# Will this change to a Trainium2 kernel pass its check?

The kernel runs 3 model parts in a row (vith, stable3, phimoe) on the 8 cores of one Trainium2 chip. It is written with Tile and Bass and kept as a source tree under src/, which a build step joins into one file. The check builds it, runs it in the instruction-level simulator with the race detector on, and compares the outputs with a reference. The source before the change passes.

## The change

~~~diff
--- a/src/phimoe/load.py
+++ b/src/phimoe/load.py
@@ -6,11 +6,11 @@
     return [Load(w, *((w[:, :, n * c.FF:(n + 1) * c.FF], rows_of(env.ins["phimoe_" + name][e, :, :])) for n, name in enumerate(("w_gate", "w_up"))))]
 def down(env):
     env.w_down3, loads = {}, []
-    rows = [env.ins["phimoe_w_down"][e, :, :].rearrange("(j m) d -> m j d", m=c.FT) for e in range(c.EXPERTS)]
+    rows = [env.ins["phimoe_w_down"][e, :, :].rearrange("(j m) d -> j m d", m=c.FT) for e in range(c.EXPERTS)]
     for n in range(4):
         for e in range(c.EXPERTS):
             w = env.w_down3[e, n] = env.place("phimoe.w_down", 4 * e + n)
-            loads.append(Load(w, *((w[64 * (m % 2):64 * (m % 2) + 64, m // 2, :], rows[e][m, :, n * 512:(n + 1) * 512]) for m in range(c.FT))))
+            loads.append(Load(w, *((w[64 * odd:64 * odd + 64, 0:4 - odd, :], rows[e][:, odd::2, n * 512:(n + 1) * 512]) for odd in range(2))))
     return loads
 def gates(env):
     g = env.gates = env.place("phimoe.gates")
--- a/src/schedule.py
+++ b/src/schedule.py
@@ -19,7 +19,7 @@
     env.arena = Arena(sbuf, psum, bufs, SBUF_BYTES)
     print("arena peak", env.arena.peak)
     env.stream, env.rank0, env.moves = Stream(env), Rank0(env), {}
-    env.x1, env.x1_parts, env.h2T_all, env.hidT, env.got, env.y0, env.got_mix, env.got3, env.w_in = {}, {}, {}, {}, {}, {}, {}, {}, {}
+    env.x1, env.x1_parts, env.h2T_all, env.hidT, env.got, env.y0, env.got_mix, env.got3, env.w_in, env.mixT = ({} for _ in range(10))
     with tc.manual_schedule(engines={PE, ACT, DVE, POOL}):
         begin(env)
         vith(env)
@@ -50,14 +50,13 @@
         ln2.clear(env, g)
     bias = fold.Bias(env, (attend.MIX, 0, 1)).steps()
     attn.run(env, bias[0:5])
-    for g in c.GROUPS:
-        oproj.begin(env, g)
+    oproj.begin(env, c.Z)
     for n in range(3):
         oproj.piece(env, c.Z, n)
+    oproj.begin(env, c.R)
     h2 = ln2.normalize(env, c.Z)
     oproj.piece(env, c.R, 0)
     ln2.turned(env, c.Z, h2)
-    down.open_exchanges(env, c.Z)
     ln2.keep(env, c.Z)
     oproj.piece(env, c.R, 1)
     oproj.piece(env, c.R, 2)
@@ -65,13 +64,15 @@
     for step in bias[5:]:
         step()
     warm.pe(env, 10, 2)
-    up.run(env, c.Z, [lambda: ln2.turned(env, c.R, h2), lambda: ln2.keep(env, c.R)], fold.weight_steps(env),
+    weights = fold.weight_steps(env)
+    up.run(env, c.Z, [lambda: ln2.turned(env, c.R, h2), lambda: ln2.keep(env, c.R)], weights[0:6],
            lambda last: env.stream.start(moe_load.up(env, 0), after=last))
+    down.open_exchanges(env, c.Z)
     lm_hand.open_exchanges(env)
     down.open_exchanges(env, c.R)
     layer.begin(env)
     sums = reduce.Reduce(env, c.Z, (0, 1, 2))
-    down.run(env, c.Z, [lambda m=m: sums.begin(m) for m in range(3)])
+    down.run(env, c.Z, [lambda m=m: sums.begin(m) for m in range(3)], weights[6:])
     up.run(env, c.R)
     moe.prepare(env)
     for m in range(3):
--- a/src/stable3/fold.py
+++ b/src/stable3/fold.py
@@ -3,7 +3,6 @@
 from src.common.env import F32
 from src.stable3 import config as c
 OP = mybir.AluOpType
-ACT = mybir.ActivationFunctionType
 STRIP = 32
 def columns(env):
     b = env.b_cols = env.place("stable3.b_cols")
@@ -30,6 +29,6 @@
     return [lambda k=k: _weight(env, k) for k in range(c.KT)]
 def _weight(env, k):
     lo, hi, gain = env.w_lo[:, :, k, :], env.w_hi[:, :, k, :], env.consts.column
-    env.nc.scalar.activation(lo, lo, ACT.Copy, scale=gain("stable3_g_a", k))
+    env.nc.vector.tensor_scalar_mul(lo, lo, gain("stable3_g_a", k))
     env.nc.vector.scalar_tensor_tensor(lo, hi, gain("stable3_g_a", c.KT + k), lo, op0=OP.mult, op1=OP.add)
 
--- a/src/vith/attn.py
+++ b/src/vith/attn.py
@@ -1,5 +1,5 @@
 from concourse import mybir
-from src.common import attend, mm, turn
+from src.common import attend, mm
 from src.common.env import BF16
 from src.common.exchange import Exchange
 from src.vith import config as c
@@ -37,29 +37,18 @@
         attend.weights(env, env.pT[self.g][:, first:first + n, j, :], ps[:], c.SCALE)
 class Mix:
     def __init__(self, env, g):
-        self.env, self.g, self.rows = env, g, {}
-        self.sendA, self.sendB = env.place(g.buf("mixA")), env.place(g.buf("mixB"))
+        self.env, self.g, self.rows = env, g, env.place(g.buf("mix"))
     def values(self, n):
         env, pT = self.env, self.env.pT[self.g]
-        ps = env.bank((attend.MIX, attend.SCORES[0])[n % 2], [128, c.HEADS, c.HD + 1], name="mix")
+        ps = env.bank((attend.MIX, *attend.SCORES[0:1], attend.SCORES[1])[n % 3], [128, c.HEADS, c.HD + 1], name="mix")
         for h in range(c.HEADS):
             mm.group(env, ps[:, h, :], [(pT[:, h, j, n * 128:(n + 1) * 128], env.v[:, j, h, :]) for j in range(c.TILES)])
-        rows = self.rows[n] = env.place("vith.mix", n % 3)
-        attend.divide(env, rows[:].rearrange("p (h e) -> p h e", h=c.HEADS), ps[:], c.HEADS, c.HD)
-    def turn(self, n):
-        env, rows = self.env, self.rows[n]
-        pA, pB = (env.bank(attend.SCORES[1] + x, [128, 128], BF16, "mixT") for x in range(2))
-        turn.block(env, pA[:], rows[:, 0:128])
-        turn.block(env, pB[0:32, :], rows[:, 128:160])
-        own = slice(16 * n, 16 * n + 16)
-        mm.copy(env, "act", self.sendA[:, :, own], pA[:].rearrange("p (s b) -> p s b", b=16))
-        mm.copy(env, "dve", self.sendB[:, :, own], pB[0:32, :].rearrange("p (s b) -> p s b", b=16))
+        attend.divide(env, self.rows[:, n, :].rearrange("p (h e) -> p h e", h=c.HEADS), ps[:], c.HEADS, c.HD)
     def send(self):
-        self.env.moves[self.g, "mix"].send(("rearrange", self.sendA, "R p S j -> S p R j", {}),
-                                           ("rearrange", self.sendB, "R (x b) S j -> S (R b) x j", {"b": 16}))
+        self.env.moves[self.g, "mix"].scatter(self.rows, "R (S b) i f -> S (i b) R f", b=16)
 def open_exchange(env, g):
-    env.got_mix[g] = env.place(g.buf("gotA")), env.place(g.buf("gotB"))
-    env.moves[g, "mix"] = Exchange(env, *env.got_mix[g])
+    env.got_mix[g] = env.place(g.buf("got_mix"))
+    env.moves[g, "mix"] = Exchange(env, env.got_mix[g])
 def run(env, fillers):
     env.pT = {}
     z0, z1, r = Unit(env, c.Z, (0,)), Unit(env, c.Z, (1,)), Unit(env, c.R, (0, 1))
@@ -76,19 +65,16 @@
     z.values(0)
     r.rows()
     z.values(1)
-    for n in range(4):
+    back[0]()
+    z.values(2)
+    back[1]()
+    z.values(3)
+    z.send()
+    for n in range(2, 6):
         back[n]()
-        z.turn(n)
-        if n < 2:
-            z.values(n + 2)
-    z.send()
-    back[4]()
-    back[5]()
     mm.load_table(env, ACT.Gelu_apprx_tanh)
     m = Mix(env, c.R)
     m.values(0)
     m.values(1)
-    m.turn(0)
-    m.turn(1)
     m.send()
 
--- a/src/vith/down.py
+++ b/src/vith/down.py
@@ -6,13 +6,16 @@
     env.got[g] = [env.place(g.buf("got"), m) for m in range(3)]
     for m, (_, width) in enumerate(c.cuts()):
         env.moves[g, "down", m] = Exchange(env, env.got[g][m][:, :, 0:width])
-def run(env, g, between=()):
+def run(env, g, between=(), fillers=()):
+    fillers = list(fillers)
     for m, (at, width) in enumerate(c.cuts()):
         part = env.place(g.buf("part"), m)
         for n in range(g.tiles):
             ps = env.bank(BANKS[(g.tiles * m + n) % 3], [128, width], name="down")
             mm.group(env, ps[:], [(env.hidT[g][:, f, n * 128:(n + 1) * 128], env.w_down[:, f, at:at + width]) for f in range(c.FT)])
             mm.copy(env, "act" if n % 2 else "dve", part[:, n, 0:width], ps[:])
+            if fillers:
+                fillers.pop(0)()
         env.moves[g, "down", m].scatter(part[:, :, 0:width], "R (S b) i d -> S (R b) i d", b=16)
         if m < len(between):
             between[m]()
--- a/src/vith/load.py
+++ b/src/vith/load.py
@@ -10,13 +10,11 @@
     loads.insert(3, Load(b, *((b[:, n * 160:(n + 1) * 160], env.ins["vith_b_" + x][:].unsqueeze(0)) for n, x in enumerate("qkv"))))
     return loads
 def rest(env):
-    w_o = env.ins["vith_w_o"][:, :].rearrange("(r f) d -> r f d", r=8)
-    A, B = env.w_oA, env.w_oB = env.place("vith.w_oA"), env.place("vith.w_oB")
+    w_o = env.w_o = env.place("vith.w_o")
     env.b_o, env.b_down = env.place("vith.b_o"), env.place("vith.b_down")
     env.w_up, env.w_down = env.place("vith.w_up"), env.place("vith.w_down")
     return [
-        Load(A, (A[:], w_o[:, 0:128, :].rearrange("r p d -> p r d"))),
-        Load(B, *((B[16 * r:16 * r + 16, :, :], w_o[r, 128:160, :].rearrange("(x b) d -> b x d", b=16)) for r in range(8))),
+        Load(w_o, (w_o[:], rows_of(env.ins["vith_w_o"]))),
         Load(env.b_o, (env.b_o[:], env.ins["vith_b_o"][:].unsqueeze(0))),
         Load(env.b_down, (env.b_down[:], env.ins["vith_b_down"][:].partition_broadcast(64))),
         Load(env.w_up, (env.w_up[:], rows_of(env.ins["vith_w_up"]))),
--- a/src/vith/oproj.py
+++ b/src/vith/oproj.py
@@ -1,13 +1,21 @@
+from src.common import mm, turn
+from src.common.env import BF16
 from src.vith import config as c
 def begin(env, g):
+    mixT, got = env.place(g.buf("mixT")), env.got_mix[g][:].rearrange("t r f -> t (r f)")
+    for half in range(2):
+        n = c.KT // 2
+        ps = env.bank(6 + half, [128, n, g.own], BF16, "mixT")
+        for k in range(n):
+            turn.block(env, ps[:, k, :], turn.features(got, c.KT, half * n + k))
+        mm.copy(env, "act" if half else "dve", mixT[:, half * n:half * n + n, :], ps[:])
+    env.mixT[g] = mixT
     env.x1[g] = [env.bank((0 if g is c.Z else 3) + n, [g.own, width], name="x1") for n, (_, width) in enumerate(c.cuts())]
 def piece(env, g, n):
-    nc, (gotA, gotB), (at, width) = env.nc, env.got_mix[g], c.cuts()[n]
+    nc, (at, width) = env.nc, c.cuts()[n]
     out, cols = env.x1[g][n][:], slice(at, at + width)
     nc.tensor.matmul(out, env.consts.ones[0:1, 0:g.own], env.b_o[:, cols], start=True, stop=False)
     nc.tensor.matmul(out, env.consts.ident[0:g.own, 0:g.own], env.x_own[g][:, cols], start=False, stop=False)
-    for r in range(8):
-        nc.tensor.matmul(out, gotA[:, r, :], env.w_oA[:, r, cols], start=False, stop=False)
-    for x in range(2):
-        nc.tensor.matmul(out, gotB[:, x, :], env.w_oB[:, x, cols], start=False, stop=x == 1)
+    for k in range(c.KT):
+        nc.tensor.matmul(out, env.mixT[g][:, k, :], env.w_o[:, k, cols], start=False, stop=k == c.KT - 1)
 
--- a/src/vith/plan.py
+++ b/src/vith/plan.py
@@ -10,9 +10,7 @@
     Buf("vith.qk", (P, 320), BF16, "vith.qkv", "vith.qkv", 3),
     Buf("vith.v", (P, c.TILES, c.HEADS, c.HD + 1), BF16, "vith.qkv", "vith.attn.r"),
     Buf("vith.qkT", (P, 4, c.TOKENS), BF16, "start", "vith.attn.r"),
-    Buf("vith.mix", (P, 160), BF16, "vith.attn.z", "vith.attn.r", 3),
-    Buf("vith.w_oA", (P, 8, c.DIM), BF16, "start", "vith.oproj.r"),
-    Buf("vith.w_oB", (P, 2, c.DIM), BF16, "start", "vith.oproj.r"),
+    Buf("vith.w_o", (P, c.KT, c.DIM), BF16, "start", "vith.oproj.r"),
     Buf("vith.b_o", (1, c.DIM), BF16, "start", "vith.oproj.r"),
     Buf("vith.b_down", (64, c.DIM), BF16, "start", "vith.up.z"),
     Buf("vith.w_up", (P, c.KT, c.FF), BF16, "start", "vith.up.r"),
@@ -25,10 +23,9 @@
     turned = at("ln2") if g is c.Z else "vith.up.z"
     return (
         Buf(g.buf("pT"), (P, c.HEADS, c.TILES, g.tokens), BF16, "vith.attn.z", at("attn")),
-        Buf(g.buf("mixA"), (P, 8, g.own), BF16, at("attn"), at("oproj")),
-        Buf(g.buf("mixB"), (32, 8, g.own), BF16, at("attn"), at("oproj")),
-        Buf(g.buf("gotA"), (P, 8, g.own), BF16, "start", at("oproj")),
-        Buf(g.buf("gotB"), (P, 2, g.own), BF16, "start", at("oproj")),
+        Buf(g.buf("mix"), (P, g.tiles, 160), BF16, at("attn"), at("oproj")),
+        Buf(g.buf("got_mix"), (g.own, 8, 160), BF16, "start", at("oproj")),
+        Buf(g.buf("mixT"), (P, c.KT, g.own), BF16, at("oproj"), at("oproj")),
         Buf(g.buf("x_own"), (g.own, c.DIM), BF16, "start", at("oproj")),
         Buf(g.buf("x1_hi"), (P, c.DIM), BF16, "vith.attn.z", at("reduce")),
         Buf(g.buf("x1_lo"), (P, c.DIM), BF16, "vith.attn.z", at("reduce")),
~~~

## Review

The diff moves oproj.begin, down.open_exchanges and the fold steps inside src/schedule.py, and gives oproj.begin PSUM banks 6 and 7. This look, at the hunks of that file, asks in what order the phases are emitted and what stands between the moved calls.

~~~text
$ cat -n src/schedule.py | sed -n '1,80p'
1	import concourse.bass as bass
2	from concourse import mybir
3	from src.common import attend, consts, warm
4	from src.common.arena import Arena
5	from src.common.consts import Consts
6	from src.common.rank0 import Rank0
7	from src.common.stream import Stream
8	from src.phimoe import config as mc, hand as moe_hand, layer as moe, load as moe_load, plan as moe_plan, route
9	from src.stable3 import fold, hand as lm_hand, layer, load as lm_load, oproj as lm_oproj, plan as lm_plan, reduce as lm_reduce
10	from src.vith import attn, config as c, down, front, ln2, load, oproj, plan, reduce, up
11	PE, ACT, DVE, POOL = (getattr(mybir.EngineType, name) for name in ("PE", "Activation", "DVE", "Pool"))
12	SBUF_BYTES = 205 * 1024
13	def run(env, stack):
14	    tc, nc = env.tc, env.nc
15	    bufs = consts.BUFFERS + warm.BUFFERS + plan.BUFFERS + lm_plan.BUFFERS + moe_plan.BUFFERS
16	    sbuf = stack.enter_context(tc.tile_pool(name="arena", bufs=1))
17	    psum = stack.enter_context(tc.tile_pool(name="banks", bufs=1, space=bass.MemoryType.PSUM))
18	    env.small = stack.enter_context(tc.tile_pool(name="small", bufs=4))
19	    env.arena = Arena(sbuf, psum, bufs, SBUF_BYTES)
20	    print("arena peak", env.arena.peak)
21	    env.stream, env.rank0, env.moves = Stream(env), Rank0(env), {}
22	    env.x1, env.x1_parts, env.h2T_all, env.hidT, env.got, env.y0, env.got_mix, env.got3, env.w_in = {}, {}, {}, {}, {}, {}, {}, {}, {}
23	    with tc.manual_schedule(engines={PE, ACT, DVE, POOL}):
24	        begin(env)
25	        vith(env)
26	        stable3(env)
27	        phimoe(env)
28	def begin(env):
29	    env.consts = k = Consts(env)
30	    warm.begin(env)
31	    env.stream.start([k.columns_load(0)] + load.first(env) + [k.columns_load(1)] + lm_load.qkv(env) + load.rest(env) + lm_load.rest(env)
32	                     + moe_load.gates(env))
33	    load.own_rows(env)
34	    env.qkT = env.place("vith.qkT")
35	    attend.pad(env, env.qkT, 2)
36	    k.make_columns(0)
37	    warm.pe(env, 22, 7)
38	    front.begin(env)
39	def constants(env):
40	    env.consts.rest()
41	    env.consts.make_columns(1)
42	    fold.columns(env)
43	    for g in c.GROUPS:
44	        attn.open_exchange(env, g)
45	    route.constants(env)
46	def vith(env):
47	    front.run(env, constants)
48	    for g in c.GROUPS:
49	        ln2.open_exchanges(env, g)
50	        ln2.clear(env, g)
51	    bias = fold.Bias(env, (attend.MIX, 0, 1)).steps()
52	    attn.run(env, bias[0:5])
53	    for g in c.GROUPS:
54	        oproj.begin(env, g)
55	    for n in range(3):
56	        oproj.piece(env, c.Z, n)
57	    h2 = ln2.normalize(env, c.Z)
58	    oproj.piece(env, c.R, 0)
59	    ln2.turned(env, c.Z, h2)
60	    down.open_exchanges(env, c.Z)
61	    ln2.keep(env, c.Z)
62	    oproj.piece(env, c.R, 1)
63	    oproj.piece(env, c.R, 2)
64	    h2 = ln2.normalize(env, c.R)
65	    for step in bias[5:]:
66	        step()
67	    warm.pe(env, 10, 2)
68	    up.run(env, c.Z, [lambda: ln2.turned(env, c.R, h2), lambda: ln2.keep(env, c.R)], fold.weight_steps(env),
69	           lambda last: env.stream.start(moe_load.up(env, 0), after=last))
70	    lm_hand.open_exchanges(env)
71	    down.open_exchanges(env, c.R)
72	    layer.begin(env)
73	    sums = reduce.Reduce(env, c.Z, (0, 1, 2))
74	    down.run(env, c.Z, [lambda m=m: sums.begin(m) for m in range(3)])
75	    up.run(env, c.R)
76	    moe.prepare(env)
77	    for m in range(3):
78	        sums.finish(m)
79	    warm.pe(env, 8, 3)
80	    lm_hand.run(env, env.y0[c.Z][0:c.Z.own, :], (6, 7))
~~~

Against that file, the diff moves down.open_exchanges for Z from line 60 to after the up.run call of lines 68 and 69, and opens the PSUM tiles x1 of R later. From the plan hunks of the diff, this look asks which phases exist and which tiles live while mix, got_mix and mixT do.

~~~text
$ cat -n src/vith/plan.py | sed -n '1,60p'
1	from src.common.arena import Buf
2	from src.common.env import BF16, P
3	from src.vith import config as c
4	ONCE = (
5	    Buf("vith.x", (P, c.DIM), BF16, "start", "vith.qkv", 6),
6	    Buf("vith.xn", (P, c.DIM), BF16, "vith.qkv", "vith.qkv", 4),
7	    Buf("vith.hT", (P, c.KT, c.TOKENS), BF16, "vith.qkv", "vith.qkv"),
8	    Buf("vith.w_qkv", (P, 3, c.KT, 160), BF16, "start", "vith.qkv"),
9	    Buf("vith.b_qkv", (1, c.QKV), BF16, "start", "vith.qkv"),
10	    Buf("vith.qk", (P, 320), BF16, "vith.qkv", "vith.qkv", 3),
11	    Buf("vith.v", (P, c.TILES, c.HEADS, c.HD + 1), BF16, "vith.qkv", "vith.attn.r"),
12	    Buf("vith.qkT", (P, 4, c.TOKENS), BF16, "start", "vith.attn.r"),
13	    Buf("vith.mix", (P, 160), BF16, "vith.attn.z", "vith.attn.r", 3),
14	    Buf("vith.w_oA", (P, 8, c.DIM), BF16, "start", "vith.oproj.r"),
15	    Buf("vith.w_oB", (P, 2, c.DIM), BF16, "start", "vith.oproj.r"),
16	    Buf("vith.b_o", (1, c.DIM), BF16, "start", "vith.oproj.r"),
17	    Buf("vith.b_down", (64, c.DIM), BF16, "start", "vith.up.z"),
18	    Buf("vith.w_up", (P, c.KT, c.FF), BF16, "start", "vith.up.r"),
19	    Buf("vith.w_down", (P, c.FT, c.DIM), BF16, "start", "vith.down.r"),
20	)
21	def _group(g):
22	    def at(stage):
23	        return "stable3.qkv" if (stage, g) == ("reduce", c.R) else f"vith.{stage}.{g.name}"
24	    last = "stable3.reduce" if g is c.Z else "phimoe.hand"
25	    turned = at("ln2") if g is c.Z else "vith.up.z"
26	    return (
27	        Buf(g.buf("pT"), (P, c.HEADS, c.TILES, g.tokens), BF16, "vith.attn.z", at("attn")),
28	        Buf(g.buf("mixA"), (P, 8, g.own), BF16, at("attn"), at("oproj")),
29	        Buf(g.buf("mixB"), (32, 8, g.own), BF16, at("attn"), at("oproj")),
30	        Buf(g.buf("gotA"), (P, 8, g.own), BF16, "start", at("oproj")),
31	        Buf(g.buf("gotB"), (P, 2, g.own), BF16, "start", at("oproj")),
32	        Buf(g.buf("x_own"), (g.own, c.DIM), BF16, "start", at("oproj")),
33	        Buf(g.buf("x1_hi"), (P, c.DIM), BF16, "vith.attn.z", at("reduce")),
34	        Buf(g.buf("x1_lo"), (P, c.DIM), BF16, "vith.attn.z", at("reduce")),
35	        Buf(g.buf("h2"), (g.own, c.DIM), BF16, at("ln2"), turned),
36	        Buf(g.buf("h2T"), (P, c.KT // 2, g.own), BF16, at("ln2"), turned, 2),
37	        Buf(g.buf("h2T_all"), (P, 8, c.KT // 2, g.own), BF16, "vith.attn.z", at("up"), 2),
38	        Buf(g.buf("hidT"), (P, c.FT, g.tokens), BF16, at("up"), at("down")),
39	        Buf(g.buf("part"), (P, g.tiles, 512), BF16, at("down"), at("reduce"), 3),
40	        Buf(g.buf("got"), (P, g.tiles, 512), BF16, "vith.ln2.z", at("reduce"), 3),
41	        Buf(g.buf("y0"), (P, c.DIM), BF16, "vith.ln2.r", last),
42	    )
43	BUFFERS = ONCE + _group(c.Z) + _group(c.R)
~~~

The plan lines gave the lifetimes: gotA, gotB from start to oproj, h2T_all from vith.attn.z, got from vith.ln2.z, all named by phase. Following the import of Buf on line 1, this look asks how src/common/arena.py places a tile and hands memory to a later tile.

~~~text
$ cat -n src/common/arena.py | sed -n '1,75p'
1	import random
2	from dataclasses import dataclass
3	from concourse import mybir
4	from src.common import clock
5	BANK = 2048
6	GRAIN = 64
7	@dataclass(frozen=True)
8	class Buf:
9	    name: str
10	    shape: tuple
11	    dtype: object
12	    first: str
13	    last: str
14	    copies: int = 1
15	    @property
16	    def bytes(self):
17	        n = mybir.dt.size(self.dtype)
18	        for d in self.shape[1:]:
19	            n *= d
20	        return -(-n // GRAIN) * GRAIN
21	    @property
22	    def life(self):
23	        return clock.at(self.first), clock.at(self.last)
24	def _fit(bufs):
25	    placed, offsets = [], {}
26	    for b in bufs:
27	        size, (lo, hi) = b.bytes * b.copies, b.life
28	        assert lo <= hi, f"{b.name}: lives backwards"
29	        at = 0
30	        for o, n in sorted((o, n) for o, n, (s, e) in placed if s <= hi and lo <= e):
31	            if at + size <= o:
32	                break
33	            at = max(at, o + n)
34	        placed.append((at, size, (lo, hi)))
35	        offsets[b.name] = at
36	    return offsets, max(o + n for o, n, _ in placed)
37	def solve(bufs, limit):
38	    rng = random.Random(1)
39	    by_size = sorted(bufs, key=lambda b: (-b.bytes * b.copies, b.name))
40	    best = _fit(by_size)
41	    for _ in range(400):
42	        if best[1] <= limit:
43	            break
44	        best = min(best, _fit(sorted(by_size, key=lambda b: -b.bytes * b.copies * rng.uniform(0.5, 2))), key=lambda f: f[1])
45	    assert best[1] <= limit, f"the buffers need {best[1]} bytes of {limit}"
46	    return best
47	class Arena:
48	    def __init__(self, sbuf, psum, bufs, limit):
49	        self.sbuf, self.psum = sbuf, psum
50	        self.bufs = {b.name: b for b in bufs}
51	        assert len(self.bufs) == len(bufs), "two buffers of one name"
52	        self.offsets, self.peak = solve(bufs, limit)
53	        self.count = 0
54	    def place(self, name, copy=0):
55	        b = self.bufs[name]
56	        assert 0 <= copy < b.copies
57	        self.count += 1
58	        label = f"{name.replace('.', '_')}_{self.count}"
59	        return self.sbuf.tile(list(b.shape), b.dtype, name=label, tag=label, offset=self.offsets[name] + copy * b.bytes)
60	    def bank(self, first, shape, dtype, name="ps"):
61	        self.count += 1
62	        label = f"{name}_{self.count}"
63	        return self.psum.tile(list(shape), dtype, name=label, tag=label, offset=first * BANK)
~~~

arena.py answered: offsets come from lifetimes inclusive of both phases, and the limit assertion on line 45 applies to all buffers, while banks are placed at first times 2048. Following clock.at on line 23, this look asks in which order src/common/clock.py ranks the phases, as the moved calls may fall outside a lifetime.

~~~text
$ cat -n src/common/clock.py | sed -n '1,40p'
1	STAGES = (
2	    "start",
3	    "vith.qkv", "vith.attn.z", "vith.attn.r",
4	    "vith.oproj.z", "vith.ln2.z", "vith.oproj.r", "vith.ln2.r",
5	    "vith.up.z", "vith.down.z", "vith.up.r", "vith.reduce.z", "stable3.hand", "vith.down.r",
6	    "stable3.qkv", "stable3.first", "stable3.attn", "phimoe.hand",
7	    "phimoe.up", "stable3.reduce", "phimoe.down", "phimoe.reduce",
8	    "end",
9	)
10	def at(stage):
11	    return STAGES.index(stage)
~~~

arena.py handed each tile a fixed offset. From the Exchange import in the src/vith/attn.py hunk and the moved down.open_exchanges, this look asks what src/common/exchange.py does at opening, in scatter and in send, and which semaphores it uses.

~~~text
$ cat -n src/common/exchange.py | sed -n '1,70p'
1	import concourse.bass as bass
2	from src.common.env import CORES
3	GROUPS = [list(range(CORES))]
4	def whole(x):
5	    return x if isinstance(x, bass.AP) else x[:]
6	class Exchange:
7	    count = 0
8	    def __init__(self, env, *dsts):
9	        self.env, self.dsts = env, [whole(d) for d in dsts]
10	        Exchange.count += 1
11	        with env.tc.collective(replica_groups=GROUPS, shared_outs=self.dsts, sems=1, stream=f"exchange{Exchange.count}") as self.cc:
12	            (self.sem,) = self.cc.sems
13	            self.cc.wait_entry_barrier(synchronizes=self.dsts)
14	    def send(self, *moves):
15	        total = 0
16	        for dst, (kind, src, pattern, sizes) in zip(self.dsts, moves, strict=True):
17	            total += self.cc.remote_dma_broadcast_einops(dst, whole(src), remote_sem=self.sem, sizes=sizes, **{kind: pattern})
18	        self.cc.wait_inc(self.sem, total, acquire=self.dsts)
19	    def gather(self, src, pattern, **sizes):
20	        self.send(("repeat", src, pattern, sizes))
21	    def scatter(self, src, pattern, **sizes):
22	        self.send(("rearrange", src, pattern, sizes))
~~~

clock.py ranks vith.oproj.z, vith.ln2.z, vith.oproj.r; exchange.py opens with an entry barrier, and send ends in a cc.wait_inc on the exchange's semaphore with acquire=self.dsts. In the changed schedule oproj.begin for R writes mixT before ln2.normalize for Z, so mixT of R, declared vith.oproj.r, may share bytes with h2 or h2T of Z. When does ln2.normalize place and write h2?

~~~text
$ cat -n src/vith/ln2.py | sed -n '1,60p'
1	from src.common import mm, norm, turn
2	from src.common.env import BF16
3	from src.common.exchange import Exchange
4	from src.vith import config as c
5	def normalize(env, g):
6	    mean, rstd = norm.stats_of(env, [[x[:] for x in env.x1[g]]], c.EPS)
7	    h2 = env.place(g.buf("h2"))
8	    shift = norm.shift_of(env, mean, rstd)
9	    for n, (at, width) in enumerate(c.cuts()):
10	        out, x = h2[:, at:at + width], env.x1[g][n][:]
11	        if n == 0:
12	            norm.apply(env, "act", out, x, rstd, shift)
13	        else:
14	            norm.normalize(env, out, x, mean, rstd)
15	    return h2
16	def open_exchanges(env, g):
17	    env.h2T_all[g] = [env.place(g.buf("h2T_all"), x) for x in range(2)]
18	    for x in range(2):
19	        env.moves[g, "h2T", x] = Exchange(env, env.h2T_all[g][x])
20	def turned(env, g, h2):
21	    n = c.KT // 2
22	    for x in range(2):
23	        h2T = env.place(g.buf("h2T"), x)
24	        ps = [env.bank(bank, [128, n, g.own], BF16, "h2T") for bank in (6 if g is c.Z else 2, 7)]
25	        for k in range(n):
26	            turn.block(env, ps[k % 2][:, k, :], turn.features(h2, c.KT, n * x + k))
27	        for k in range(n):
28	            norm.gain_bias(env, "act" if k % 2 else "dve", h2T[:, k, :], ps[k % 2][:, k, :],
29	                           env.consts.column("vith_g_m", n * x + k), env.consts.column("vith_b_m", n * x + k))
30	        env.moves[g, "h2T", x].gather(h2T, "R p k j -> S p R k j")
31	def keep(env, g):
32	    hi, lo = env.x1_parts[g]
33	    for n, (at, width) in enumerate(c.cuts()):
34	        cols = (slice(0, g.own), slice(at, at + width))
35	        mm.copy(env, "act", hi[cols], env.x1[g][n][:])
36	        env.nc.vector.tensor_sub(lo[cols], env.x1[g][n][:], hi[cols])
37	    own = slice(0, g.own)
38	    env.nc.vector.tensor_add(lo[own, :], lo[own, :], env.b_down[own, :])
39	def clear(env, g):
40	    env.x1_parts[g] = env.place(g.buf("x1_hi")), env.place(g.buf("x1_lo"))
41	    for part in env.x1_parts[g]:
42	        for row in (32, 64):
43	            if row >= g.own:
44	                env.nc.gpsimd.memset(part[row:row * 2, :], 0.0)
~~~

ln2.py places h2 of Z at line 7 and writes it through lines 9 to 14, while mixT of R would still be wanted by oproj.piece for R at schedule.py lines 58, 62 and 63. Whether they share bytes depends on the first fit in arena.py over every Buf. Which buffers outside vith are live around vith.oproj.r?

~~~text
$ grep -rnE 'Buf\(([^"g]|"[^v])|BUFFERS =' src
src/stable3/plan.py:4:BUFFERS = (
src/stable3/plan.py:5:    Buf("stable3.w_lo", (P, 3, c.KT, c.WIDTH), BF16, "start", "stable3.first"),
src/stable3/plan.py:6:    Buf("stable3.w_hi", (P, 3, c.KT, c.WIDTH), BF16, "start", "vith.down.z"),
src/stable3/plan.py:7:    Buf("stable3.b_cols", (P, 2 * c.KT, 32), BF16, "start", "vith.up.z"),
src/stable3/plan.py:8:    Buf("stable3.bias", (P, 3 * c.WIDTH), BF16, "start", "stable3.first"),
src/stable3/plan.py:9:    Buf("stable3.w_o", (P, 3, c.DIM), BF16, "start", "phimoe.hand"),
src/stable3/plan.py:10:    Buf("stable3.trig", (P, 2, c.TILES, c.ROPE), BF16, "start", "stable3.first"),
src/stable3/plan.py:11:    Buf("stable3.zn", (c.OWN, c.HALF), BF16, "stable3.hand", "stable3.hand"),
src/stable3/plan.py:12:    Buf("stable3.zT", (P, c.KT // 2, c.OWN), BF16, "stable3.hand", "stable3.hand", 2),
src/stable3/plan.py:13:    Buf("stable3.zT_all", (P, 8, c.KT // 2, c.OWN), BF16, "vith.up.z", "stable3.qkv", 2),
src/stable3/plan.py:14:    Buf("stable3.hT", (P, c.KT, P), BF16, "stable3.hand", "stable3.first", c.TILES),
src/stable3/plan.py:15:    Buf("stable3.qk", (P, 2 * c.HEADS, c.HD), BF16, "stable3.qkv", "stable3.first", 4),
src/stable3/plan.py:16:    Buf("stable3.turned", (P, 4, 2 * c.HEADS, c.ROPE), BF16, "stable3.qkv", "stable3.first", 2),
src/stable3/plan.py:17:    Buf("stable3.v", (P, c.TILES, c.HEADS, c.HD + 1), BF16, "vith.down.z", "stable3.attn"),
src/stable3/plan.py:18:    Buf("stable3.qkT", (P, 2 * c.HEADS, c.TOKENS), BF16, "vith.down.z", "stable3.attn"),
src/stable3/plan.py:19:    Buf("stable3.pT", (P, c.HEADS, c.PT[-1]), BF16, "stable3.first", "stable3.attn"),
src/stable3/plan.py:20:    Buf("stable3.mix", (P, c.WIDTH), BF16, "stable3.first", "stable3.attn", 2),
src/stable3/plan.py:21:    Buf("stable3.mixT", (P, 3, c.TOKENS), BF16, "vith.down.z", "phimoe.hand"),
src/stable3/plan.py:22:    Buf("stable3.part.0", (P, 2, c.DIM // 2), BF16, "stable3.first", "phimoe.hand", 2),
src/stable3/plan.py:23:    Buf("stable3.got.0", (P, 2, c.DIM // 2), BF16, "vith.up.r", "phimoe.hand", 2),
src/stable3/plan.py:24:    Buf("stable3.part.1", (P, 2, c.DIM // 2), BF16, "stable3.attn", "stable3.reduce", 2),
src/stable3/plan.py:25:    Buf("stable3.got.1", (P, 2, c.DIM // 2), BF16, "stable3.first", "stable3.reduce", 2),
src/stable3/plan.py:26:    Buf("stable3.y1.0", (P, c.DIM), BF16, "stable3.first", "phimoe.reduce"),
src/stable3/plan.py:27:    Buf("stable3.y1.1", (P, c.DIM), BF16, "stable3.reduce", "phimoe.reduce"),
src/common/warm.py:3:BUFFERS = (Buf("warm", (P, 512), BF16, "start", "end"),)
src/common/consts.py:13:BUFFERS = (
src/common/consts.py:14:    Buf("ident", (P, P), BF16, "start", "end"),
src/common/consts.py:15:    Buf("neg_ident", (P, P), BF16, "start", "stable3.attn"),
src/common/consts.py:16:    Buf("ones", (1, P), BF16, "start", "end"),
src/common/consts.py:17:    Buf("neg_half", (P, 1), F32, "start", "end"),
src/common/consts.py:18:    Buf("sel", (P, 2 * SEL + 16), BF16, "start", "end"),
src/common/consts.py:19:    Buf("mask_tr", (P, P), BF16, "start", "stable3.attn"),
src/common/consts.py:20:    Buf("mask_rt", (P, P), BF16, "start", "stable3.attn"),
src/common/consts.py:21:    Buf("raw", (P, WIDTH), BF16, "start", "vith.attn.z", 2),
src/common/consts.py:22:    Buf("columns", (P, WIDTH), F32, "start", "end"),
src/common/consts.py:23:    Buf("strips", (P, P), BF16, "start", "stable3.first"),
src/vith/plan.py:43:BUFFERS = ONCE + _group(c.Z) + _group(c.R)
src/phimoe/plan.py:6:BUFFERS = (
src/phimoe/plan.py:7:    Buf("phimoe.w_in.0", (P, c.KT, 2 * c.FF), BF16, "vith.up.z", "phimoe.up"),
src/phimoe/plan.py:8:    Buf("phimoe.w_in.1", (P, c.KT, 2 * c.FF), BF16, "stable3.first", "phimoe.up"),
(60 lines in all)
~~~

The list showed stable3 and common buffers, many from start and a few from vith.down.z on; w_hi lives to vith.down.z, which still covers the moved fold steps. It was cut off in phimoe. Which lifetimes and shapes does the rest of src/phimoe/plan.py hold, since the first fit depends on all of them?

~~~text
$ cat -n src/phimoe/plan.py | sed -n '1,45p'
1	from concourse import mybir
2	from src.common.arena import Buf
3	from src.common.env import BF16, F32, P
4	from src.phimoe import config as c
5	SLOTS = c.EXPERTS * c.CHUNK
6	BUFFERS = (
7	    Buf("phimoe.w_in.0", (P, c.KT, 2 * c.FF), BF16, "vith.up.z", "phimoe.up"),
8	    Buf("phimoe.w_in.1", (P, c.KT, 2 * c.FF), BF16, "stable3.first", "phimoe.up"),
9	    Buf("phimoe.w_down", (P, 4, c.DIM // 4), BF16, "phimoe.hand", "phimoe.down", 4 * c.EXPERTS),
10	    Buf("phimoe.gates", (P, 2, c.EXPERTS), BF16, "start", "phimoe.down"),
11	    Buf("phimoe.route", (P, 6, 2, c.EXPERTS), F32, "vith.up.z", "phimoe.down"),
12	    Buf("phimoe.upper", (P, P), BF16, "start", "vith.down.z"),
13	    Buf("phimoe.all_ones", (P, P), BF16, "start", "vith.down.z"),
14	    Buf("phimoe.iota", (P, c.CHUNK), F32, "start", "phimoe.down"),
15	    Buf("phimoe.sel", (P, 2, SLOTS), BF16, "vith.up.z", "phimoe.down", 2),
16	    Buf("phimoe.spread", (P, 2, SLOTS), BF16, "vith.up.z", "phimoe.down"),
17	    Buf("phimoe.back", (SLOTS, 2, P), BF16, "vith.up.z", "phimoe.down", 2),
18	    Buf("phimoe.flag", (1, 1), mybir.dt.int32, "vith.up.z", "phimoe.down"),
19	    Buf("phimoe.hn", (c.OWN, c.DIM), BF16, "phimoe.hand", "phimoe.hand"),
20	    Buf("phimoe.h_all", (P, 2, c.DIM), BF16, "stable3.first", "phimoe.down"),
21	    Buf("phimoe.hT", (P, c.KT, SLOTS), BF16, "phimoe.up", "phimoe.down"),
22	    Buf("phimoe.silu", (P, 4, c.CHUNK), F32, "phimoe.up", "phimoe.down", c.EXPERTS),
23	    Buf("phimoe.hid", (P, 4, c.CHUNK), BF16, "phimoe.up", "phimoe.down", 2 * c.EXPERTS),
24	    Buf("phimoe.y", (SLOTS, c.DIM), BF16, "phimoe.up", "phimoe.down"),
25	    Buf("phimoe.extra", (P, 2, c.DIM), BF16, "phimoe.up", "phimoe.down"),
26	    Buf("phimoe.part", (P, 2, c.HALF), BF16, "phimoe.down", "phimoe.reduce", c.HALVES),
27	    Buf("phimoe.got", (P, 2, c.HALF), BF16, "stable3.first", "phimoe.reduce", c.HALVES),
28	    Buf("phimoe.y2", (c.OWN, c.HALF), BF16, "phimoe.reduce", "phimoe.reduce", c.HALVES),
29	)
~~~

The plan lines give shapes in config names such as c.KT, c.FF, g.own and g.tiles. To turn the lifetimes into offsets for mixT of R against h2 and h2T of Z, this look asks for the values of those constants and of the token groups over src.

~~~text
$ grep -rnE '^(P|KT|FT|DIM|OWN|HALF|WIDTH|ROPE|TILES|HEADS|HD|TOKENS|PT|SEL|FF|QKV|MIX|SCORES|Z|R|CORES|CAP|[A-Z0-9_]+(, [A-Z0-9_]+)+) *(,.*)?= |^    def (own|tiles)|Group\(' src
src/stable3/config.py:1:TOKENS, DIM, HALF = 512, 2560, 1280
src/stable3/config.py:2:TILES, KT = 4, HALF // 128
src/stable3/config.py:3:HEADS, HD, ROPE = 4, 80, 10
src/stable3/config.py:4:WIDTH = HEADS * HD
src/stable3/config.py:5:EPS, SCALE = 1e-6, 0.111803399
src/stable3/config.py:6:OWN = 64
src/stable3/config.py:7:MIX = ((0, 128), (128, 128), (256, 64))
src/stable3/config.py:8:PT = (0, 512, 896, 1152, 1280)
src/schedule.py:11:PE, ACT, DVE, POOL = (getattr(mybir.EngineType, name) for name in ("PE", "Activation", "DVE", "Pool"))
src/common/rank0.py:5:POOL, SP = mybir.EngineType.Pool, mybir.EngineType.SP
src/common/consts.py:11:WIDTH = sum(n for _, n in COLUMNS)
src/common/consts.py:12:SEL, EARLY = 48, 2
src/common/env.py:5:P = 128
src/common/env.py:6:CORES = 8
src/common/attend.py:8:SCORES, WEIGHTS, ROWS, MIX = (0, 2), (4, 5), 6, 7
src/vith/config.py:2:TOKENS, DIM = 768, 1280
src/vith/config.py:3:TILES, KT = TOKENS // 128, DIM // 128
src/vith/config.py:4:HEADS, HD = 2, 80
src/vith/config.py:5:QKV = 3 * HEADS * HD
src/vith/config.py:6:FF, FT = 640, 5
src/vith/config.py:7:EPS, SCALE = 1e-6, 0.111803399
src/vith/config.py:14:    def own(self):
src/vith/config.py:24:Z, R = Group("z", 2, 4), Group("r", 0, 2)
src/vith/front.py:4:TURN, QKV, HEADS = (0, 1, 2, 7), (3, 4), (5, 6)
src/phimoe/config.py:1:TOKENS, DIM, KT = 256, 2048, 16
src/phimoe/config.py:2:EXPERTS, FF = 2, 448
src/phimoe/config.py:3:CHUNK, CHUNKS = 64, TOKENS // 64
src/phimoe/config.py:5:OWN = 32
src/phimoe/config.py:6:FT = 7
src/phimoe/config.py:8:HALF = DIM // HALVES
src/phimoe/route.py:7:GATE, MASK, POS, SLOT, TOTAL = range(5)
~~~

Values gave: mixT of R 640 bytes at stage 6, h2 of Z 2560 and h2T of Z 1280 at stage 5, disjoint for _fit, and both take the first gap, likely 25600 after vith.w_o's 25600 bytes by size order. From sbuf.tile with offset in arena.py: where does the library say what a new tile over an older one waits for?

~~~text
$ grep -rnE '(overlap|releas).*(offset|tile|wait|cycle)|deadlock|cycle of' docs
(library or docs, not printed)
~~~

One match was docs/trainium-docs/programming-models/02-tile.md line 48: tiles placed by offset may lie over one another, and the first write to one is held back until every tile written before it on those bytes has been used for the last time. Which order counts as earlier, and what becomes of an older tile that is read after the overlap, is open for mixT of R against h2 of Z. What do lines 34 to 70 say?

~~~text
$ cat -n docs/trainium-docs/programming-models/02-tile.md | sed -n '34,70p'
(library or docs, not printed)
~~~

No printed line shows the arena peak of the changed plan, and the exact offset of mixT of R stays open. Unopened as well: src/common/turn.py, the stream's counting of Load parts, and the readers of the moved exchanges. Does the changed kernel build, or does mixT of R meet h2 or h2T of Z in memory and close a cycle of waits?

## Verdict

1. The change writes mixT of R in oproj.begin(R) before ln2.normalize(Z). Its last reader, oproj.piece(R, 2), still follows ln2.turned(Z).
2. The new Buf declares mixT of R at vith.oproj.r alone (stage 6 in clock.py). h2 and h2T of Z live at vith.ln2.z alone (stage 5). arena.py line 30 sees no conflict, so they may share bytes. Before, no tile first declared at vith.oproj.r existed in the vith plan.
3. Size order puts vith.w_o at 0, 10*1280*2 = 25600 bytes. h2 of Z (1280*2 = 2560) and mixT of R (10*32*2 = 640) then each likely take the first gap, 25600. The random search of arena.py lines 42 to 44 may shift this, but both still seek the lowest gap among nearly the same neighbours; open, yet overlap is likely.
4. Per 02-tile.md line 48, the first write of h2 of Z (ln2.py lines 9 to 14) then waits for oproj.piece(R, 2) on PE. That stands behind the transposes of ln2.turned(Z), which read h2 of Z. This is a cycle.
5. The lifetimes of w_hi (to vith.down.z) and got of Z (from vith.ln2.z) cover the moved fold steps and exchange opening. Scatter order i*16+b equals the old own slice. The phimoe w_down slices name the same rows. turn.py and the stream's counts are open, weighed as lesser.
6. The build likely refuses the kernel with a deadlock.

Forecast: deadlock.

## The check

~~~text
tile_stack_vith_stable3_phimoe.py: 44 modules, 1483 lines
E   concourse.bass_interp.DeadlockException: Deadlock detected!
E   Tile phimoe_w_down_354_2970 (needed by I-5121, InstRemoteWaitInc from src/common/stream.py:12) is waiting for a slot of tag 'phimoe_w_down_354' (without tag= or offset=, a tile's tag is its name) of pool 'arena' (bufs=1); live tiles on the bytes of that tag's free slots: stable3_w_lo_16_127.
E   Tile phimoe_w_down_348_2964 (needed by I-5115, InstRemoteWaitInc from src/common/stream.py:12) is waiting for a slot of tag 'phimoe_w_down_348' (without tag= or offset=, a tile's tag is its name) of pool 'arena' (bufs=1); live tiles on the bytes of that tag's free slots: stable3_w_lo_16_127.
E   Tile phimoe_w_down_352_2968 (needed by I-5119, InstRemoteWaitInc from src/common/stream.py:12) is waiting for a slot of tag 'phimoe_w_down_352' (without tag= or offset=, a tile's tag is its name) of pool 'arena' (bufs=1); live tiles on the bytes of that tag's free slots: stable3_w_lo_16_127.
E   Tile phimoe_w_down_350_2966 (needed by I-5117, InstRemoteWaitInc from src/common/stream.py:12) is waiting for a slot of tag 'phimoe_w_down_350' (without tag= or offset=, a tile's tag is its name) of pool 'arena' (bufs=1); live tiles on the bytes of that tag's free slots: stable3_w_lo_16_127.
E   Tile vith_h2_z_144_981 (needed by I-986, InstTensorScalarPtr from src/common/norm.py:26) is waiting for a slot of tag 'vith_h2_z_144' (without tag= or offset=, a tile's tag is its name) of pool 'arena' (bufs=1); live tiles on the bytes of that tag's free slots: vith_mixT_r_138_954.
E   If tiles on the same bytes must be live at the same time, give one of them other bytes, for example with offset= or a larger ring window.
Core 0 deadlocked waiting for tile slot phimoe_w_down_354_2970 (space=SB, bytes=524288, tag=Some("phimoe_w_down_354_arena_95")) in I-5121
Core 0 deadlocked waiting for tile slot phimoe_w_down_348_2964 (space=SB, bytes=524288, tag=Some("phimoe_w_down_348_arena_95")) in I-5115
Core 0 deadlocked waiting for tile slot phimoe_w_down_352_2968 (space=SB, bytes=524288, tag=Some("phimoe_w_down_352_arena_95")) in I-5119
Core 0 deadlocked waiting for tile slot phimoe_w_down_350_2966 (space=SB, bytes=524288, tag=Some("phimoe_w_down_350_arena_95")) in I-5117
Core 0 deadlocked waiting for tile slot vith_h2_z_144_981 (space=SB, bytes=327680, tag=Some("vith_h2_z_144_arena_95")) in I-986
Core 0 deadlocked waiting for tile slot vith_h2_z_144_981 (space=SB, bytes=327680, tag=Some("vith_h2_z_144_arena_95")) in I-985
(cores stuck: [0]; every core's waits and its program are in check.log)
1 failed
~~~

## Finding the cause

The output showed vith_h2_z waiting for a slot whose bytes hold vith_mixT_r, at src/common/norm.py line 26, and four phimoe_w_down tiles held off by stable3_w_lo. Which arena peak was printed, and what does check.log list for the tiles vith_h2_z and vith_mixT_r?

~~~text
$ grep -rnE 'arena peak|vith_h2_z|mixT_r|I-98[0-9][^0-9]' check.log
3:Core 0, ins I-987, InstTensorScalarPtr from src/common/norm.py:26 deadlocked waiting for instruction I-986, InstTensorScalarPtr from src/common/norm.py:26 to start in instruction I-987
4:Core 0, ins I-1003, InstMatmult from src/common/turn.py:3 deadlocked waiting for instruction I-987, InstTensorScalarPtr from src/common/norm.py:26 to complete in instruction I-1003
5:Core 0, ins I-1003, InstMatmult from src/common/turn.py:3 deadlocked waiting for instruction I-986, InstTensorScalarPtr from src/common/norm.py:26 to complete in instruction I-1003
6:Core 0, ins I-1003, InstMatmult from src/common/turn.py:3 deadlocked waiting for instruction I-985, InstActivation from src/common/norm.py:29 to complete in instruction I-1003
7:Core 0, ins I-1004, InstMatmult from src/common/turn.py:3 deadlocked waiting for instruction I-987, InstTensorScalarPtr from src/common/norm.py:26 to complete in instruction I-1004
8:Core 0, ins I-1004, InstMatmult from src/common/turn.py:3 deadlocked waiting for instruction I-986, InstTensorScalarPtr from src/common/norm.py:26 to complete in instruction I-1004
9:Core 0, ins I-1004, InstMatmult from src/common/turn.py:3 deadlocked waiting for instruction I-985, InstActivation from src/common/norm.py:29 to complete in instruction I-1004
11:Core 0, ins I-1005, InstMatmult from src/common/turn.py:3 deadlocked waiting for instruction I-987, InstTensorScalarPtr from src/common/norm.py:26 to complete in instruction I-1005
12:Core 0, ins I-1005, InstMatmult from src/common/turn.py:3 deadlocked waiting for instruction I-986, InstTensorScalarPtr from src/common/norm.py:26 to complete in instruction I-1005
13:Core 0, ins I-1005, InstMatmult from src/common/turn.py:3 deadlocked waiting for instruction I-985, InstActivation from src/common/norm.py:29 to complete in instruction I-1005
16:Core 0, ins I-1006, InstMatmult from src/common/turn.py:3 deadlocked waiting for instruction I-987, InstTensorScalarPtr from src/common/norm.py:26 to complete in instruction I-1006
17:Core 0, ins I-1006, InstMatmult from src/common/turn.py:3 deadlocked waiting for instruction I-986, InstTensorScalarPtr from src/common/norm.py:26 to complete in instruction I-1006
18:Core 0, ins I-1006, InstMatmult from src/common/turn.py:3 deadlocked waiting for instruction I-985, InstActivation from src/common/norm.py:29 to complete in instruction I-1006
21:Core 0, ins I-1007, InstMatmult from src/common/turn.py:3 deadlocked waiting for instruction I-987, InstTensorScalarPtr from src/common/norm.py:26 to complete in instruction I-1007
22:Core 0, ins I-1007, InstMatmult from src/common/turn.py:3 deadlocked waiting for instruction I-986, InstTensorScalarPtr from src/common/norm.py:26 to complete in instruction I-1007
23:Core 0, ins I-1007, InstMatmult from src/common/turn.py:3 deadlocked waiting for instruction I-985, InstActivation from src/common/norm.py:29 to complete in instruction I-1007
[cut]
~~~

The printed lines of check.log show no arena peak; those from line 4 to 23 show PE transposes at turn.py line 3 waiting for I-985 to I-987, the h2 writes at norm.py lines 26 and 29. The printed lines name no separate blocker of stable3_w_lo. Does an earlier start of mixT's lifetime clear every wait?

The message names vith_h2_z, whose slot bytes still hold vith_mixT_r. The changed src/schedule.py calls oproj.begin(env, c.R), which writes mixT of R, before ln2.normalize(env, c.Z). The new Buf in src/vith/plan.py starts mixT of R only at vith.oproj.r, rank 6 in clock.py, while h2 of Z lives at vith.ln2.z, rank 5, so arena.py line 30 let them share bytes. The h2 writes I-985 and I-986 wait for the last use of mixT of R, the oproj.piece matmuls for R. Two of those pieces stand on PE behind the transposes of ln2.turned for Z, and these wait for I-985 to I-987. The cycle is closed. The stuck phimoe_w_down tiles behind stable3_w_lo are likely a consequence.

~~~diff
--- a/src/vith/plan.py
+++ b/src/vith/plan.py
@@ -25,7 +25,7 @@
         Buf(g.buf("pT"), (P, c.HEADS, c.TILES, g.tokens), BF16, "vith.attn.z", at("attn")),
         Buf(g.buf("mix"), (P, g.tiles, 160), BF16, at("attn"), at("oproj")),
         Buf(g.buf("got_mix"), (g.own, 8, 160), BF16, "start", at("oproj")),
-        Buf(g.buf("mixT"), (P, c.KT, g.own), BF16, at("oproj"), at("oproj")),
+        Buf(g.buf("mixT"), (P, c.KT, g.own), BF16, "vith.oproj.z", at("oproj")),
         Buf(g.buf("x_own"), (g.own, c.DIM), BF16, "start", at("oproj")),
         Buf(g.buf("x1_hi"), (P, c.DIM), BF16, "vith.attn.z", at("reduce")),
         Buf(g.buf("x1_lo"), (P, c.DIM), BF16, "vith.attn.z", at("reduce")),
~~~

The build likely passes and the outputs should match the reference. mixT of R then lives from vith.oproj.z to vith.oproj.r, so h2 and h2T of Z get other bytes and their writes no longer wait for the R pieces. The arena peak likely stays below the limit of 209920 bytes.

~~~text
tile_stack_vith_stable3_phimoe.py: 44 modules, 1483 lines
Relative error of output 0 in the simulator: 3.467e-03
Relative error of output 1 in the simulator: 5.079e-03
Relative error of output 2 in the simulator: 6.134e-03
1 passed
~~~

## Why

The changed src/schedule.py emits oproj.begin for R, which writes mixT of R, before ln2.normalize for Z writes h2. In src/vith/plan.py the new Buf began mixT of R at vith.oproj.r, one stage after h2 of Z ends, so arena.py saw no conflict between them. The build stopped with vith_h2_z waiting on bytes held by vith_mixT_r. Two oproj.piece calls for R, which read mixT, follow ln2.turned for Z, whose transposes check.log shows waiting for the h2 writes: a cycle. Starting mixT of R at vith.oproj.z, with the schedule untouched, passed; the runs do not isolate why the phimoe_w_down tiles were stuck.

In these runs, writing h2 of Z between the first write and the last read of mixT of R failed while both shared bytes, and the same order passed once their declared lifetimes overlapped.

Read before the verdict: src/schedule.py:1-80, src/vith/plan.py:1-60, src/common/arena.py:1-75, src/common/clock.py:1-40, src/common/exchange.py:1-70, src/vith/ln2.py:1-60, src/phimoe/plan.py:1-45, docs/trainium-docs/programming-models/02-tile.md:34-70.
